# Will this change to a Trainium2 kernel pass its check?

The kernel runs 3 model parts in a row (tinystar, lstm, stablelm) on the 8 cores of one Trainium2 chip. It is written with Tile and Bass and kept as a source tree under src/, which a build step joins into one file. The check builds it, runs it in the instruction-level simulator with the race detector on, and compares the outputs with a reference. The source before the change passes.

## The change

~~~diff
--- a/src/common/exchange.py
+++ b/src/common/exchange.py
@@ -2,18 +2,21 @@
 from concourse.libnrt import ArmIdentity, PhysicalAddress, logical_to_physical_core_id
 from concourse.replica_groups import get_dma_mask_from_physical
 from src.common.types import CORES, GROUP
-def route_to_first(arm):
-    rank = arm.logical % CORES
-    phys = logical_to_physical_core_id(arm.logical - rank, arm.node_id_4)
-    first = PhysicalAddress.from_phys(phys, arm.node_id_4)
-    return rank, first.pnc, first.rid, get_dma_mask_from_physical(arm.pa.phys, first.phys)
+def route(arm, to):
+    phys = logical_to_physical_core_id(arm.logical - arm.logical % CORES + to, arm.node_id_4)
+    target = PhysicalAddress.from_phys(phys, arm.node_id_4)
+    return target.pnc, target.rid, get_dma_mask_from_physical(arm.pa.phys, target.phys)
 def arriving_on_first():
     sums = {}
     for k in range(128):
-        rank, _, _, mask = route_to_first(arm := ArmIdentity(k, n=128))
-        sums.setdefault(arm.logical - rank, []).append(bin(mask).count("1"))
+        _, _, mask = route(arm := ArmIdentity(k, n=128), 0)
+        sums.setdefault(arm.logical - arm.logical % CORES, []).append(bin(mask).count("1"))
     (total,) = {sum(counts) for counts in sums.values()}
     return total
+def arriving_from_partner():
+    arms = [ArmIdentity(k, n=128) for k in range(128)]
+    (count,) = {bin(route(arm, arm.logical % CORES ^ 1)[2]).count("1") for arm in arms}
+    return count
 class Exchange:
     def __init__(self, core, outs=(), firsts=(), stream=None):
         self.core, self.outs, self.firsts, self.left = core, list(outs), list(firsts), len(outs) + len(firsts)
@@ -38,16 +41,34 @@
     def send_to_first(self, parts):
         cc = self.collective
         for arm in self.core.tc.SwitchCoreId([mybir.EngineType.Pool], n=128):
-            rank, pid, routing_id, mask = route_to_first(arm)
-            route = dict(pid=pid, routing_id=routing_id, dma_engine_mask=mask)
+            rank = arm.logical % CORES
+            pid, routing_id, mask = route(arm, 0)
             for n, mine in parts.items():
                 recv, local = cc.sems[2 * (len(self.outs) + n) : 2 * (len(self.outs) + n) + 2]
-                cc.remote_dma(self.firsts[n][1](rank), mine, remote_sem=recv, local_sem=local, **route)
+                at = dict(pid=pid, routing_id=routing_id, dma_engine_mask=mask)
+                cc.remote_dma(self.firsts[n][1](rank), mine, remote_sem=recv, local_sem=local, **at)
                 cc.wait_inc(local, bin(mask).count("1"), acquire_for_writing=[mine])
                 if rank == 0:
                     cc.wait_inc(recv, arriving_on_first(), acquire=[self.firsts[n][0]])
         for _ in parts:
             self._sent()
+class PairExchange:
+    def __init__(self, core, outs):
+        self.core, self.outs, self.left = core, list(outs), len(outs)
+        self.manager = core.tc.collective(replica_groups=GROUP, shared_outs=self.outs, sems=2 * self.left, stream="first", alternate_barrier_sems=True)
+        self.collective = self.manager.__enter__()
+    def send(self, mine, part):
+        cc = self.collective
+        recv, local = cc.sems[2 * part : 2 * part + 2]
+        for arm in self.core.tc.SwitchCoreId([mybir.EngineType.Pool], n=128):
+            pid, routing_id, mask = route(arm, arm.logical % CORES ^ 1)
+            cc.remote_dma(self.outs[part], mine, remote_sem=recv, local_sem=local, pid=pid, routing_id=routing_id, dma_engine_mask=mask)
+        sent = cc.wait_inc(local, arriving_from_partner(), acquire_for_writing=[mine])
+        arrived = cc.wait_inc(recv, arriving_from_partner(), acquire=[self.outs[part]])
+        self.left -= 1
+        if not self.left:
+            self.manager.__exit__(None, None, None)
+        return sent, arrived
 def store_on_first(core, engine, out, source):
     engine.dma_start(out=out, in_=source, cond=core.pid < 1)
 
--- a/src/common/plan.py
+++ b/src/common/plan.py
@@ -24,8 +24,9 @@
     *lstm.FIXED,
     *stablelm.FIXED,
 ])
-KEYS = lay(RING, [("ring", SLOT * SLOTS)])
+KEYS = lay(RING, [("ring", SLOT * (SLOTS + 1))])
 WORK = lay(KEYS, [("keys", 65536)])
+lay(RING + SLOT * SLOTS, tinystar.IN_RING, KEYS)
 lay(WORK, tinystar.WORK)
 lay(WORK, lstm.WORK + stablelm.WORK)
 GAP = RING + stablelm.GAP
--- a/src/common/ring.py
+++ b/src/common/ring.py
@@ -1,3 +1,3 @@
 SLOT = 9216
-SLOTS = 8
+SLOTS = 7
 
--- a/src/late.py
+++ b/src/late.py
@@ -1,7 +1,7 @@
 from src.stablelm.layer import Attention
 from src.tinystar import handover
 LATE = """
-    d0 r0 d1 k2  r1 p0 d2 k1  s r2 d3 k1 b1 b1  r3 b3 b1 b1 k2 b1 o d4 p2 r4 k4 d5 p3 r5 k4 b1  b1 p4 b1 b1
+    d0 r0 d1 k2  r1 p0 d2 k1  s r2 d3 k1 b1 b1  r3 b3 b1 b1 k2 b1 o d4 p2 r4 k4 d5 p3 r5 k3 b1  b1 p4 b1 b1
     b1 d6 m6 y b2 p5  d7 r7 p6 v c b1 p7
 """
 def late_layers(core, lstm, keys, angles, y0, outs):
--- a/src/loads.py
+++ b/src/loads.py
@@ -12,13 +12,16 @@
     kv1, q1, o1, up1, down1 = tinystar.loads(ins, 1)
     return [
         kv0, q0,
-        Gate("kv0"), o0, *up0, *down0[:2], kv1, *down0[2:], q1, *keys[:2],
-        Gate("kv1+"), o1, *up1, *down1, w_in, w_back, keys[2],
-        Gate("xt"), lstm_o, *keys[3:5], sq,
+        Gate("kv0"), o0, *up0, *down0,
+        Gate("h0"), kv1, q1, o1,
+        Gate("sums0"), up1[0],
+        Gate("kv1"), up1[1], *down1, w_in, w_back, keys[0],
+        Gate("h1"), *keys[1:4],
+        Gate("xt"), lstm_o, *keys[4:6], sq,
         Gate("state0"), sk,
-        Gate("state1"), keys[5],
-        Gate("state2"), sv, *keys[6:8],
-        Gate("state3"), *keys[8:12],
+        Gate("state1"), keys[6],
+        Gate("state2"), sv, *keys[7:9],
+        Gate("state3"), *keys[9:12],
         Gate("state4"), *keys[12:], *values[0:2],
         Gate("state5"), so, *values[2:],
     ]
--- a/src/main.py
+++ b/src/main.py
@@ -3,6 +3,9 @@
 def input_shard_spec():
     columns = (None, ALL)
     return {
+        "tinystar_w_up": (None, None, "hbm"),
+        "tinystar_b_up": (None, "hbm"),
+        "tinystar_w_down": (None, "hbm", None),
         "lstm_w_o": columns,
         "lstm_b_o": (ALL,),
         "stablelm_w_q": columns,
--- a/src/schedule.py
+++ b/src/schedule.py
@@ -41,6 +41,8 @@
                 first.append(lstm_weights.turn_gate_biases(core, "up"))
             elif norm == "a1":
                 core.stable_gains.turn("total")
+            elif norm == "m1":
+                keys.turn_groups(1, "SS")
         x, lstm_input = tinystar.run(core, x, load_rest, idle)
         y0 = handover.round_output(core, x)
         lstm_input.send_first(y0)
--- a/src/tinystar/config.py
+++ b/src/tinystar/config.py
@@ -4,7 +4,7 @@
 KT = WIDTH // 128
 HEADS, HEAD = 12, 64
 PAIRS = HEADS // 2
-HIDDEN = 3072
+HIDDEN = 3072 // 2
 EPS = 1e-5
 SCALE = 0.125
 PHASES, PHASE_TOKENS = 4, 32
--- a/src/tinystar/ffn.py
+++ b/src/tinystar/ffn.py
@@ -1,52 +1,52 @@
+from src.common.exchange import PairExchange
 from src.common.matmul import accumulate
-from src.common.pipe import pipe
 from src.common.types import ACT, ALU, BF16, F32, P
 from src.tinystar.config import HIDDEN, KT, TOKENS, WIDTH
 from src.tinystar.output import HALVES
+from src.tinystar.weights import CHUNKS
 BLOCKS = HIDDEN // P
 PER_BANK = 3
-BANKS = 4
-def up(core, body, i, h, weights, hid, banks, group):
-    nc, bank = core.nc, banks[group % BANKS]
-    body.wait("tensor", "scalar", PER_BANK * (group + 1 - BANKS))
-    for n in range(PER_BANK):
-        j = PER_BANK * group + n
-        columns = weights[j // KT][:].rearrange("p k (q j) -> p k j q", j=KT)[:, :, j % KT, :]
-        last = accumulate(nc, bank[:, n, :], [(columns[:, k, :], h[:, k, :]) for k in range(KT)])
-    body.wait("scalar", "tensor", body.step("tensor", last))
-    for n in range(PER_BANK):
-        j = PER_BANK * group + n
-        bias = core.gains.at("b_up", HIDDEN // WIDTH * i + j // KT, j % KT)
-        body.step("scalar", nc.scalar.activation(hid[:, j, :], bank[:, n, :], ACT.Gelu_apprx_tanh, bias=bias))
-def down(core, body, i, weights, hid, bank, x, lo, hi, first):
+def open_exchange(core, i):
+    h = core.arena.tile("h_in", [P, KT, TOKENS], BF16, name=f"h_in{i}")
+    sums = core.arena.tile("partial_in", [P, WIDTH], F32, name=f"partial_in{i}")
+    return PairExchange(core, [h[:], sums[:]]), h, sums
+def up(core, i, h, weights, hid, role):
     nc = core.nc
-    for k in range(BLOCKS):
-        if first and k % PER_BANK == 0:
-            body.wait("tensor", "scalar", k + PER_BANK)
-        last = nc.tensor.matmul(bank[:], hid[:, k, :], weights[k // KT][:, k % KT, lo:hi], start=k == 0, stop=False)
-        if not first and k % KT == KT - 1:
-            body.step("tensor", last)
-            body.finished("tensor", weights[k // KT])
-    ones, bias = core.consts.ones[0:1, 0:TOKENS], core.rows.at("b_down", WIDTH * i + lo, hi - lo)
-    last = nc.tensor.matmul(bank[:], ones, bias, start=False, stop=True)
-    body.wait("vector", "tensor", body.step("tensor", last))
-    body.step("vector", nc.vector.tensor_tensor(x[:, lo:hi], x[:, lo:hi], bank[:], ALU.add))
-def feed_forward(core, i, x, h):
-    arena = core.arena
-    hid = arena.tile("hid", [P, BLOCKS, TOKENS], BF16, name=f"hid{i}")
-    ups = [core.stream.get(f"up{i}{j}", ahead=0) for j in range(HIDDEN // WIDTH)]
-    downs = [core.stream.get(f"down{i}{j}", ahead=0) for j in range(HIDDEN // WIDTH)]
-    banks = [arena.bank("up", [P, PER_BANK, TOKENS], F32, turn=n, name=f"up{i}_bank{n}") for n in range(BANKS)]
-    sums = [arena.bank("queries", [P, WIDTH // 2], F32, turn=n, name=f"down{i}_bank{n}") for n in range(2)]
-    with pipe(core, f"ffn{i}") as body:
-        for group in range(BLOCKS // PER_BANK):
-            up(core, body, i, h, ups, hid, banks, group)
-            if group % 2:
-                body.finished("tensor", ups[group // 2])
-        for n, (lo, hi) in enumerate(HALVES):
-            down(core, body, i, downs, hid, sums[n], x, lo, hi, n == 0)
-        body.finished("tensor", h, hid, core.consts.ones, core.rows.tile)
-        body.finished("scalar", core.gains.tile, *banks)
-        body.finished("vector", x, *sums)
+    for group in range(BLOCKS // PER_BANK):
+        bank = core.arena.bank(role, [P, PER_BANK, TOKENS], F32, turn=group, name=f"{role}{i}_bank{group}")
+        blocks = range(PER_BANK * group, PER_BANK * (group + 1))
+        for j in blocks:
+            columns = weights[j // KT][:].rearrange("p k (q j) -> p k j q", j=KT)[:, :, j % KT, :]
+            accumulate(nc, bank[:, j % PER_BANK, :], [(columns[:, k, :], h[:, k, :]) for k in range(KT)])
+        for j in blocks:
+            bias = core.gains.at("b_up", CHUNKS * i + j // KT, j % KT)
+            nc.scalar.activation(hid[:, j, :], bank[:, j % PER_BANK, :], ACT.Gelu_apprx_tanh, bias=bias)
+def down(core, i, weights, hid, role, half, bias=False):
+    lo, hi = HALVES[half]
+    bank = core.arena.bank(role, [P, WIDTH // 2], F32, turn=half, name=f"{role}{i}_bank{half}")
+    pairs = [(hid[:, k, :], weights[k // KT][:, k % KT, lo:hi]) for k in range(BLOCKS)]
+    if bias:
+        pairs.insert(0, (core.consts.ones[0:1, 0:TOKENS], core.rows.at("b_down", WIDTH * i + lo, hi - lo)))
+    accumulate(core.nc, bank[:], pairs)
+    return bank
+def feed_forward(core, i, x, h, exchange, h_in, sums_in):
+    arena, nc = core.arena, core.nc
+    core.stream.open(f"h{i}", exchange.send(h[:], 0))
+    own, other = (arena.tile("hid", [P, BLOCKS, TOKENS], BF16, at=3072 * n, name=f"hid{i}{n}") for n in range(2))
+    ups = [core.stream.get(f"up{i}{j}", ahead=0) for j in range(CHUNKS)]
+    downs = [core.stream.get(f"down{i}{j}", ahead=0) for j in range(CHUNKS)]
     core.stream.run_ahead(4)
+    up(core, i, h, ups, own, "up")
+    up(core, i, h_in, ups, other, "up_in")
+    partial = arena.tile("partial", [P, WIDTH], F32, name=f"partial{i}")
+    for half, copy in enumerate((nc.vector.tensor_copy, nc.scalar.copy)):
+        lo, hi = HALVES[half]
+        copy(partial[:, lo:hi], down(core, i, downs, other, "down_in", half)[:])
+    core.stream.open(f"sums{i}", exchange.send(partial[:], 1))
+    banks = [down(core, i, downs, own, "down", half, bias=True) for half in range(2)]
+    core.stream.run_ahead(4)
+    for half, (lo, hi) in enumerate(HALVES):
+        nc.vector.tensor_tensor(x[:, lo:hi], x[:, lo:hi], banks[half][:], ALU.add)
+        if half == 0:
+            nc.vector.tensor_tensor(x[:], x[:], sums_in[:], ALU.add)
 
--- a/src/tinystar/layer.py
+++ b/src/tinystar/layer.py
@@ -5,7 +5,7 @@
 from src.tinystar.config import HEAD, HEADS, LAYERS, TOKENS, WIDTH
 from src.tinystar.handover import Input
 from src.tinystar.project import keys_and_values, normed, queries
-from src.tinystar.ffn import feed_forward
+from src.tinystar.ffn import feed_forward, open_exchange
 from src.tinystar.output import attention_output
 def load_tokens(core, ins):
     raw = core.arena.tile("x_first", [P, WIDTH], BF16, name="x_first")
@@ -35,21 +35,22 @@
             core.nc.scalar.copy(x[:], raw[:])
             qt, kt = padded(core)
         keys_and_values(core, i, h, every, exchange)
+        exchange, h_in, sums_in = open_exchange(core, i)
         core.warm(3, "turn_keys")
         queries(core, i, h, qt)
         attention = Attention(core, i, qt, kt)
         if i == 0:
             core.consts.cast("step", "spread", "split")
-            core.stream.start("up01")
+            core.stream.start("up00")
             load_rest()
         attention.take(every)
         mix = attention.run()
         attention_output(core, i, x, mix)
+        idle(f"m{i}")
+        h = normed(core, x, i, "g_m", "b_m", f"m{i}")
+        feed_forward(core, i, x, h, exchange, h_in, sums_in)
         if i == LAYERS - 1:
             lstm_input = Input(core)
-        idle(f"m{i}")
-        h = normed(core, x, i, "g_m", "b_m", f"m{i}")
-        feed_forward(core, i, x, h)
         idle(f"a{i + 1}")
     return x, lstm_input
 
--- a/src/tinystar/plan.py
+++ b/src/tinystar/plan.py
@@ -13,6 +13,7 @@
     ("rows", 9728),
     ("wkv", 1536),
 ]
+IN_RING = [("h_in", 1536), ("partial", 3072), ("partial_in", 3072)]
 SHARED = {"const_raw": "hid", "kv": "mixed", "x_first": "mix", "gains_rows": "x", "y0t": "hid"}
 BANKS = {
     "wide": (0, 2, 2),
@@ -21,5 +22,8 @@
     "narrow": (4, 1, 3),
     "total": (7, 1, 1),
     "up": (4, 1, 4),
+    "up_in": (0, 1, 4),
+    "down_in": (4, 1, 2),
+    "down": (6, 1, 2),
 }
 
~~~

## Review

The diff shrinks the ring to seven slots, puts h_in, partial and partial_in into the freed slot, and adds a second exchange per layer. This look asks where SLOTS, KEYS, RING, WORK and the lay calls are defined and which other files place tiles relative to them.

~~~text
$ grep -rnE 'SLOTS?\b|\bRING\b|\bKEYS\b|\bWORK\b|\bGAP\b|lay\(|IN_RING|SHARED|PairExchange|Exchange\(|HIDDEN|CHUNKS' src
src/tinystar/handover.py:17:        self.exchange = Exchange(core, [self.out(0)])
src/tinystar/handover.py:43:    Exchange(core, firsts=[(rows[:, :], lambda rank: slots[rank])]).send_to_first({0: y0[:]})
src/tinystar/config.py:7:HIDDEN = 3072
src/tinystar/layer.py:31:        exchange = Exchange(core, [every[:]])
src/tinystar/plan.py:1:WORK = [
src/tinystar/plan.py:16:SHARED = {"const_raw": "hid", "kv": "mixed", "x_first": "mix", "gains_rows": "x", "y0t": "hid"}
src/tinystar/weights.py:3:from src.tinystar.config import HEAD, HIDDEN, KT, WIDTH
src/tinystar/weights.py:4:CHUNKS = HIDDEN // WIDTH
src/tinystar/weights.py:16:    for j in range(CHUNKS):
src/tinystar/weights.py:22:    up = ins["tinystar_b_up"][:, :].rearrange("l (u n) -> (l u) n", u=CHUNKS)
src/tinystar/ffn.py:4:from src.tinystar.config import HIDDEN, KT, TOKENS, WIDTH
src/tinystar/ffn.py:6:BLOCKS = HIDDEN // P
src/tinystar/ffn.py:19:        bias = core.gains.at("b_up", HIDDEN // WIDTH * i + j // KT, j % KT)
src/tinystar/ffn.py:37:    ups = [core.stream.get(f"up{i}{j}", ahead=0) for j in range(HIDDEN // WIDTH)]
src/tinystar/ffn.py:38:    downs = [core.stream.get(f"down{i}{j}", ahead=0) for j in range(HIDDEN // WIDTH)]
src/common/stream.py:2:from src.common.ring import SLOT, SLOTS
src/common/stream.py:39:            spot, at = "ring", self.slot % SLOTS * SLOT
src/common/plan.py:1:from src.common.ring import SLOT, SLOTS
src/common/plan.py:9:def lay(first, table, limit=SBUF_BYTES):
src/common/plan.py:16:RING = lay(0, [
src/common/plan.py:27:KEYS = lay(RING, [("ring", SLOT * SLOTS)])
src/common/plan.py:28:WORK = lay(KEYS, [("keys", 65536)])
src/common/plan.py:29:lay(WORK, tinystar.WORK)
src/common/plan.py:30:lay(WORK, lstm.WORK + stablelm.WORK)
src/common/plan.py:31:GAP = RING + stablelm.GAP
src/common/plan.py:32:lay(GAP, stablelm.EARLY, GAP + stablelm.GAP_BYTES)
src/common/plan.py:33:lay(GAP, stablelm.LATE, GAP + stablelm.GAP_BYTES)
src/common/plan.py:34:for table in (tinystar.SHARED, stablelm.SHARED):
src/common/ring.py:1:SLOT = 9216
src/common/ring.py:2:SLOTS = 8
src/lstm/step.py:42:            self.exchange = Exchange(core, [self.tile[:], *more], firsts, "state")
src/lstm/output.py:25:    exchange = Exchange(core, [rows[:].rearrange("s r t u -> s r (t u)")], stream="rows")
src/lstm/plan.py:2:WORK = [
src/stablelm/plan.py:2:WORK = [
src/stablelm/plan.py:12:SHARED = {"weight_sums": "smix_all", "y2_mine": "v_new", "smix": "spread_max"}
src/stablelm/plan.py:14:GAP, GAP_BYTES = 16384, 20480
~~~

The grep placed the ring and keys layout at src/common/plan.py 16 to 34 and the slot choice at src/common/stream.py 39. This look asks, from the stream.py hit, how a load picks its slot, what it waits for before overwriting, and how a Gate blocks and opens.

~~~text
$ cat -n src/common/stream.py | sed -n '1,80p'
1	from src.common.order import wait_for
2	from src.common.ring import SLOT, SLOTS
3	from src.common.types import BF16
4	SEMAPHORES = 12
5	IN_FLIGHT = 4
6	RUN = 4608
7	class Load:
8	    def __init__(self, name, shape, parts, spot=None, at=0, run=RUN):
9	        self.name, self.shape, self.parts, self.spot, self.at, self.run = name, shape, parts, spot, at, run
10	class Gate:
11	    def __init__(self, name):
12	        self.name = name
13	class Stream:
14	    def __init__(self, core, items):
15	        self.core, self.items, self.next, self.slot, self.count = core, list(items), 0, 0, 0
16	        self.landed = [core.tc.alloc_semaphore(f"landed{i}") for i in range(SEMAPHORES)]
17	        self.tiles, self.marks, self.gate, self.sections = {}, {}, None, []
18	    def open(self, name, marks):
19	        self.marks[name], self.marks[name + "+"] = marks
20	    def start(self, name):
21	        while name not in self.tiles:
22	            self._step()
23	    def run_ahead(self, count):
24	        for _ in range(count):
25	            if self.next == len(self.items) or (isinstance(self.items[self.next], Gate) and self.items[self.next].name not in self.marks):
26	                return
27	            self._step()
28	    def get(self, name, ahead=4):
29	        self.start(name)
30	        self.run_ahead(ahead)
31	        return self.tiles[name]
32	    def _step(self):
33	        item, core = self.items[self.next], self.core
34	        self.next += 1
35	        if isinstance(item, Gate):
36	            self.gate = self.marks[item.name]
37	            return
38	        if item.spot is None:
39	            spot, at = "ring", self.slot % SLOTS * SLOT
40	            self.slot += 1
41	        else:
42	            spot, at = item.spot, item.at
43	        tile = core.arena.tile(spot, item.shape, BF16, at=at, name=f"w_{item.name}")
44	        landed = self.landed[self.count % SEMAPHORES]
45	        self.count += 1
46	        done = {(landed, 16 * len(item.parts)): [tile[:]]}
47	        with core.tc.tile_critical(name=f"load_{item.name}", done=done) as section:
48	            for pick, source in item.parts:
49	                core.nc.sync.dma_start(out=pick(tile), in_=source, max_dma_last_dim=item.run).then_inc(landed, 16)
50	        if self.gate is not None:
51	            wait_for(core.tc, section, self.gate.ins.name, "bulk loads wait for the exchange")
52	        self.sections.append(section)
53	        if len(self.sections) > IN_FLIGHT:
54	            wait_for(core.tc, section, self.sections[-1 - IN_FLIGHT].name, "an exchange queues behind loads in flight")
55	        self.tiles[item.name] = tile
56	def whole(tile):
57	    return tile[:]
~~~

src/common/stream.py 32 to 55 gives each load that carries no spot of its own the next ring slot modulo SLOTS, and a Gate reads self.marks at line 36, so a mark must exist by then. This look, from the diff's hunk in src/loads.py, asks which loads precede each Gate.

~~~text
$ cat -n src/loads.py | sed -n '1,40p'
1	from src.common.stream import Gate
2	from src.lstm import weights as lstm
3	from src.stablelm import cache
4	from src.stablelm import weights as stablelm
5	from src.tinystar import weights as tinystar
6	def bulk(core, ins):
7	    keys = [cache.key_load(ins, g) for g in range(16)]
8	    values = [cache.value_load(ins, g) for g in range(16)]
9	    w_in, w_back, lstm_o = lstm.loads(ins, core.pid)
10	    sq, sk, sv, so = stablelm.loads(ins)
11	    kv0, q0, o0, up0, down0 = tinystar.loads(ins, 0)
12	    kv1, q1, o1, up1, down1 = tinystar.loads(ins, 1)
13	    return [
14	        kv0, q0,
15	        Gate("kv0"), o0, *up0, *down0[:2], kv1, *down0[2:], q1, *keys[:2],
16	        Gate("kv1+"), o1, *up1, *down1, w_in, w_back, keys[2],
17	        Gate("xt"), lstm_o, *keys[3:5], sq,
18	        Gate("state0"), sk,
19	        Gate("state1"), keys[5],
20	        Gate("state2"), sv, *keys[6:8],
21	        Gate("state3"), *keys[8:12],
22	        Gate("state4"), *keys[12:], *values[0:2],
23	        Gate("state5"), so, *values[2:],
24	    ]
~~~

The grep showed that src/common/plan.py 16 to 34 lays the ring, keys and the stablelm gap by offset. This look asks, from the diff's hunk there, which byte offsets h_in, partial, partial_in and the stablelm gap tiles receive.

~~~text
$ cat -n src/common/plan.py | sed -n '1,60p'
1	from src.common.ring import SLOT, SLOTS
2	from src.lstm import plan as lstm
3	from src.stablelm import plan as stablelm
4	from src.tinystar import plan as tinystar
5	SBUF_BYTES = 192 * 1024
6	BANK_BYTES = 2048
7	SPOTS = {}
8	BANKS = tinystar.BANKS | lstm.BANKS | stablelm.BANKS
9	def lay(first, table, limit=SBUF_BYTES):
10	    for name, size in table:
11	        assert name not in SPOTS and first % 32 == 0, name
12	        SPOTS[name] = (first, size)
13	        first += size
14	    assert first <= limit, f"{table[-1][0]} ends at {first}, {first - limit} bytes too far"
15	    return first
16	RING = lay(0, [
17	    ("fixed", 32),
18	    ("consts", 2688),
19	    ("gains", 384),
20	    ("stable_gains", 128),
21	    ("angles", 32),
22	    ("rows_late", 2560),
23	    ("small", 1024),
24	    *lstm.FIXED,
25	    *stablelm.FIXED,
26	])
27	KEYS = lay(RING, [("ring", SLOT * SLOTS)])
28	WORK = lay(KEYS, [("keys", 65536)])
29	lay(WORK, tinystar.WORK)
30	lay(WORK, lstm.WORK + stablelm.WORK)
31	GAP = RING + stablelm.GAP
32	lay(GAP, stablelm.EARLY, GAP + stablelm.GAP_BYTES)
33	lay(GAP, stablelm.LATE, GAP + stablelm.GAP_BYTES)
34	for table in (tinystar.SHARED, stablelm.SHARED):
35	    for spot, owner in table.items():
36	        SPOTS[spot] = SPOTS[owner]
~~~

src/common/plan.py 31 to 33 lays stablelm EARLY and LATE over the ring from ring offset 16384 for 20480 bytes, and loads.py has named gates whose openers are not yet seen. This look asks which loads have their own spots, who opens and starts the stream, and where the arena is defined.

~~~text
$ grep -rnE 'Load\(|stream\.(open|start|get|run_ahead)|run_ahead|def (tile|bank|turn|idle)\b|class Arena|ring"|b_up|b_down|w_up|w_down|sharing|input_shard' src
src/main.py:3:def input_shard_spec():
src/tinystar/handover.py:29:        self.core.stream.open("xt", self.send(0, self.exchange, 0))
src/tinystar/output.py:6:    w, nc = core.stream.get(f"o{i}"), core.nc
src/tinystar/layer.py:43:            core.stream.start("up01")
src/tinystar/project.py:21:    w = core.stream.get(f"kv{i}")
src/tinystar/project.py:29:    core.stream.open(f"kv{i}", exchange.send(mine[:], "R (j m) f -> S (R m) j f", sizes={"m": 16}))
src/tinystar/project.py:32:    w = core.stream.get(f"q{i}")
src/tinystar/weights.py:9:    kv = Load(f"kv{i}", [P, KT, 2 * HEAD], [
src/tinystar/weights.py:13:    q = Load(f"q{i}", [P, KT, WIDTH], [(whole, spread(w["q"]))])
src/tinystar/weights.py:14:    o = Load(f"o{i}", [P, KT, WIDTH], [(whole, w["o"].rearrange("(k p) n -> p k n", p=P))])
src/tinystar/weights.py:18:        ups.append(Load(f"up{i}{j}", [P, KT, WIDTH], [(whole, spread(w["up"][:, cut]))]))
src/tinystar/weights.py:19:        downs.append(Load(f"down{i}{j}", [P, KT, WIDTH], [(whole, spread(w["down"][cut, :]))]))
src/tinystar/weights.py:22:    up = ins["tinystar_b_up"][:, :].rearrange("l (u n) -> (l u) n", u=CHUNKS)
src/tinystar/weights.py:23:    return [(k, ins[f"tinystar_{k}"][:, :]) for k in ("g_a", "b_a", "g_m", "b_m")] + [("b_up", up)]
src/tinystar/weights.py:26:    return [(k, flat(k)) for k in ("b_k", "b_v", "b_q", "b_o", "b_down")]
src/tinystar/ffn.py:19:        bias = core.gains.at("b_up", HIDDEN // WIDTH * i + j // KT, j % KT)
src/tinystar/ffn.py:30:    ones, bias = core.consts.ones[0:1, 0:TOKENS], core.rows.at("b_down", WIDTH * i + lo, hi - lo)
src/tinystar/ffn.py:37:    ups = [core.stream.get(f"up{i}{j}", ahead=0) for j in range(HIDDEN // WIDTH)]
src/tinystar/ffn.py:38:    downs = [core.stream.get(f"down{i}{j}", ahead=0) for j in range(HIDDEN // WIDTH)]
src/tinystar/ffn.py:51:    core.stream.run_ahead(4)
src/tinystar/attend.py:12:    def bank(self, role, shape, dtype, name):
src/tinystar/attend.py:80:    def turn(self, b):
src/schedule.py:22:        core.stream.start("q0")
src/schedule.py:38:        def idle(norm):
src/common/arena.py:2:class Arena:
src/common/arena.py:8:    def tile(self, spot, shape, dtype, at=0, name=None):
src/common/arena.py:14:    def bank(self, role, shape, dtype, turn=0, name=None):
src/common/stream.py:23:    def run_ahead(self, count):
src/common/stream.py:30:        self.run_ahead(ahead)
src/common/stream.py:39:            spot, at = "ring", self.slot % SLOTS * SLOT
src/common/plan.py:27:KEYS = lay(RING, [("ring", SLOT * SLOTS)])
src/common/vectors.py:11:    def turn(self, role):
src/lstm/step.py:46:        self.core.stream.open(f"state{self.t}", self.exchange.send(mine[:], "R p f -> S p R f", part=self.part))
src/lstm/output.py:28:    core.stream.open("rows", exchange.send(flat, "R (c j) f -> S (j c) R f", sizes={"c": 8}))
src/lstm/layer.py:12:        self.w_in, self.w_back, self.w_o = stream.get("w_in"), stream.get("w_back"), stream.get("lstm_o")
src/lstm/layer.py:25:            self.core.stream.open(f"state{t}", self.input.send(ahead, following.exchange, 1))
src/lstm/layer.py:37:            self.core.stream.run_ahead(20)
src/lstm/weights.py:12:        Load("w_in", [P, KT, 4, P], gate_blocks(ins["lstm_w_in"], pid), "ring", WEIGHTS["w_in"]),
src/lstm/weights.py:13:        Load("w_back", [P, KT, 4, P], gate_blocks(ins["lstm_w_back"], pid), "ring", WEIGHTS["w_back"]),
src/lstm/weights.py:14:        Load("lstm_o", [P, KT, P], [(whole, ins["lstm_w_o"][:, :].rearrange("(k p) n -> p k n", p=P))], "ring", WEIGHTS["lstm_o"]),
(51 lines in all)
~~~

src/lstm/weights.py 12 to 14 puts w_in, w_back and lstm_o at fixed offsets WEIGHTS inside the ring, so they may now lie beside or over h_in, partial and partial_in at ring offset 7 times 9216. This look, from WEIGHTS and the stablelm gap, asks for these offsets and for the spots of the keys, values and other stablelm loads.

~~~text
$ grep -rnE 'WEIGHTS|EARLY|LATE =|GAP|"(ring|keys|up|queries|hid|h_in|partial|partial_in|mixed|narrow|total|wide)"|key_load|value_load|Load\(f?"?(k|v|s)' src
src/tinystar/handover.py:22:        bank = arena.bank("narrow", [P, KT, TOKENS], BF16, turn=0, name="y0t_bank")
src/tinystar/output.py:7:    core.warm(6, "total")
src/tinystar/output.py:9:        bank = core.arena.bank("queries", [P, WIDTH // 2], F32, turn=turn, name=f"o{i}_bank{turn}")
src/tinystar/layer.py:28:    core.warm(26, "wide")
src/tinystar/layer.py:32:        before = None if i else lambda: core.gains.turn("total")
src/tinystar/project.py:13:        core.warm(7, "total")
src/tinystar/project.py:17:    turn_blocks(core, lambda k: h[:, k, :], [view[:, k, :] for k in range(KT)], "narrow", 0, tag, column(gain), column(bias))
src/tinystar/project.py:22:    bank = arena.bank("total", [P, 2 * HEAD], F32, name=f"kv{i}_bank")
src/tinystar/project.py:33:    banks = [arena.bank("wide", [P, 3, TOKENS], F32, turn=j, name=f"q{i}_bank{j}") for j in range(2)]
src/tinystar/plan.py:11:    ("mixed", 768),
src/tinystar/plan.py:12:    ("hid", 6144),
src/tinystar/plan.py:16:SHARED = {"const_raw": "hid", "kv": "mixed", "x_first": "mix", "gains_rows": "x", "y0t": "hid"}
src/tinystar/plan.py:18:    "wide": (0, 2, 2),
src/tinystar/plan.py:19:    "queries": (0, 1, 2),
src/tinystar/plan.py:21:    "narrow": (4, 1, 3),
src/tinystar/plan.py:22:    "total": (7, 1, 1),
src/tinystar/plan.py:23:    "up": (4, 1, 4),
src/tinystar/weights.py:8:    w = {k: ins[f"tinystar_w_{k}"][i] for k in ("q", "k", "v", "o", "up", "down")}
src/tinystar/weights.py:9:    kv = Load(f"kv{i}", [P, KT, 2 * HEAD], [
src/tinystar/weights.py:18:        ups.append(Load(f"up{i}{j}", [P, KT, WIDTH], [(whole, spread(w["up"][:, cut]))]))
src/tinystar/ffn.py:36:    hid = arena.tile("hid", [P, BLOCKS, TOKENS], BF16, name=f"hid{i}")
src/tinystar/ffn.py:39:    banks = [arena.bank("up", [P, PER_BANK, TOKENS], F32, turn=n, name=f"up{i}_bank{n}") for n in range(BANKS)]
src/tinystar/ffn.py:40:    sums = [arena.bank("queries", [P, WIDTH // 2], F32, turn=n, name=f"down{i}_bank{n}") for n in range(2)]
src/tinystar/attend.py:20:            bank = self.bank("narrow", [HEAD, 4, P], BF16, f"kt{half}")
src/tinystar/attend.py:36:        bank = self.bank("wide", [P, 8, P], F32, f"s{b}{t}")
src/tinystar/attend.py:46:        turned = self.bank("narrow", [TILES, P], BF16, f"maxt{b}")
src/tinystar/attend.py:55:        bank = self.bank("narrow", [P, ROWS], F32, f"t{b}{j}")
src/tinystar/attend.py:66:            self.total[b] = core.arena.bank("total", [P, TILES, HEAD + 1], F32, name=f"o{self.i}{b}")
src/tinystar/attend.py:77:        mixed = self.mixed[b] = core.arena.tile("mixed", [P, TILES, HEAD], BF16, at=384 * place, name=f"mixed{self.i}{b}")
src/tinystar/attend.py:82:        bank = self.bank("narrow", [HEAD, TILES, P], BF16, f"mixt{b}")
src/tinystar/attend.py:94:        self.core.warm(4, "total")
src/schedule.py:40:                first.extend(lstm_state.turn_state(core, *late[0], keys.role, "narrow"))
src/schedule.py:41:                first.append(lstm_weights.turn_gate_biases(core, "up"))
src/schedule.py:43:                core.stable_gains.turn("total")
src/common/stream.py:39:            spot, at = "ring", self.slot % SLOTS * SLOT
src/common/plan.py:27:KEYS = lay(RING, [("ring", SLOT * SLOTS)])
src/common/plan.py:28:WORK = lay(KEYS, [("keys", 65536)])
src/common/plan.py:31:GAP = RING + stablelm.GAP
src/common/plan.py:32:lay(GAP, stablelm.EARLY, GAP + stablelm.GAP_BYTES)
src/common/plan.py:33:lay(GAP, stablelm.LATE, GAP + stablelm.GAP_BYTES)
(66 lines in all)
~~~

That list was cut before the lstm and stablelm folders, so it did not show the WEIGHTS offsets or the gap tables; both remain open. This look narrows the names from src/common/plan.py and src/lstm/weights.py, and asks how the arena uses SPOTS and where key and value loads lie.

~~~text
$ grep -rnE '^(WEIGHTS|GAP|EARLY|LATE|SHARED|FIXED)\b|WEIGHTS = |SPOTS\[|SPOTS$|BANKS\[|alloc_tile|at_address|offset=|address|, "(ring|keys)"|Load\(f?"(key|value|s)|turn_groups|run_ahead\(self|cond=|wait_inc|remote_dma|alternate|stream="|queue' src
src/tinystar/plan.py:16:SHARED = {"const_raw": "hid", "kv": "mixed", "x_first": "mix", "gains_rows": "x", "y0t": "hid"}
src/schedule.py:49:        keys.turn_groups(2)
src/common/arena.py:1:from src.common.plan import BANKS, BANK_BYTES, SPOTS
src/common/arena.py:9:        first, size = SPOTS[spot]
src/common/arena.py:13:        return self.sbuf.tile(shape, dtype, name=name or f"{spot}_{self.count}", offset=first + at)
src/common/arena.py:15:        first, width, slots = BANKS[role]
src/common/arena.py:19:        return self.psum.tile(shape, dtype, name=name or f"{role}_{self.count}", offset=bank * BANK_BYTES)
src/common/stream.py:23:    def run_ahead(self, count):
src/common/stream.py:54:            wait_for(core.tc, section, self.sections[-1 - IN_FLIGHT].name, "an exchange queues behind loads in flight")
src/common/plan.py:12:        SPOTS[name] = (first, size)
src/common/plan.py:31:GAP = RING + stablelm.GAP
src/common/plan.py:36:        SPOTS[spot] = SPOTS[owner]
src/common/exchange.py:20:        self.local_inc = core.nc.gpsimd.remote_dma_broadcast_local_sem_inc
src/common/exchange.py:21:        ties = {} if outs else dict(alternate_barrier_sems=True)
src/common/exchange.py:33:        inc = cc.remote_dma_broadcast_einops(out, mine, remote_sem=recv, repeat=pattern, sizes=sizes, local_sem=local)
src/common/exchange.py:34:        sent = cc.wait_inc(local, self.local_inc, acquire_for_writing=[mine])
src/common/exchange.py:35:        arrived = cc.wait_inc(recv, inc, acquire=[out])
src/common/exchange.py:45:                cc.remote_dma(self.firsts[n][1](rank), mine, remote_sem=recv, local_sem=local, **route)
src/common/exchange.py:46:                cc.wait_inc(local, bin(mask).count("1"), acquire_for_writing=[mine])
src/common/exchange.py:48:                    cc.wait_inc(recv, arriving_on_first(), acquire=[self.firsts[n][0]])
src/common/exchange.py:52:    engine.dma_start(out=out, in_=source, cond=core.pid < 1)
src/lstm/output.py:5:EARLY = 2
src/lstm/output.py:25:    exchange = Exchange(core, [rows[:].rearrange("s r t u -> s r (t u)")], stream="rows")
src/lstm/plan.py:1:FIXED = [("state", 3072), ("cell", 768), ("state_mine", 384), ("h0", 2048), ("c0", 256), ("lstm_b_o", 256), ("gate_bias", 32)]
src/lstm/plan.py:9:WEIGHTS = {"w_in": 36864, "w_back": 45056, "lstm_o": 53248}
src/lstm/weights.py:12:        Load("w_in", [P, KT, 4, P], gate_blocks(ins["lstm_w_in"], pid), "ring", WEIGHTS["w_in"]),
src/lstm/weights.py:13:        Load("w_back", [P, KT, 4, P], gate_blocks(ins["lstm_w_back"], pid), "ring", WEIGHTS["w_back"]),
src/lstm/weights.py:14:        Load("lstm_o", [P, KT, P], [(whole, ins["lstm_w_o"][:, :].rearrange("(k p) n -> p k n", p=P))], "ring", WEIGHTS["lstm_o"]),
src/late.py:3:LATE = """
src/late.py:25:            keys.turn_groups(int(value), "SS" if attention else "VS")
src/stablelm/plan.py:1:FIXED = [("stable_gains_rows", 2048)]
src/stablelm/plan.py:12:SHARED = {"weight_sums": "smix_all", "y2_mine": "v_new", "smix": "spread_max"}
src/stablelm/plan.py:13:WEIGHTS = {"sk": 0, "sv": 8192, "so": 55296, "sq": 63488}
src/stablelm/plan.py:14:GAP, GAP_BYTES = 16384, 20480
src/stablelm/plan.py:15:EARLY = [
src/stablelm/plan.py:23:LATE = [
src/stablelm/weights.py:8:    out = [Load(f"s{k}", [P, KT, MINE], halves(k), "ring", WEIGHTS[f"s{k}"], run=512) for k in ("q", "k", "v")]
src/stablelm/weights.py:10:    return out + [Load("so", [P, KT, MINE], [(whole, o)], "ring", WEIGHTS["so"])]
src/stablelm/cache.py:11:    return Load(f"keys{g}", [P, GROUP_SEQS, 2, P], [(flat, group(ins["stablelm_k_past"], g))], "keys", 4096 * g)
src/stablelm/cache.py:13:    return Load(f"values{g}", [P, GROUP_SEQS, 2, P], [(flat, group(ins["stablelm_v_past"], g))], *values_spot(g))
(41 lines in all)
~~~

src/lstm/plan.py 9 puts w_in at ring offset 36864, where slot 4 (4 times 9216) begins, likely up11's slot; stablelm sq at 63488 overlaps h_in from 64512. src/common/arena.py 13 passes explicit offsets. This look asks how the library treats a tile allocated over a live one, and when it releases.

~~~text
$ grep -rnE 'overlap|release_(tile|after|on)|auto.?release|def (release|tile|wait_for_release|alloc)\b|[Dd]eadlock|use.after|last (use|read|access)|evict' docs
(library or docs, not printed)
~~~

The search pointed to docs/trainium-docs/programming-models/02-tile.md lines 48, 62 and 206, on placement by offset and on orders that cannot run. This look follows src/common/arena.py 13 there and asks what happens when an overlapping tile is written before a later-written read of the older tile.

~~~text
$ cat -n docs/trainium-docs/programming-models/02-tile.md | sed -n '36,72p'
(library or docs, not printed)
~~~

02-tile.md 48 says that Tile itself makes the first write of an overlapping tile wait for the last use of the tiles written before. So w_in would wait for the readers of the load in slot 4. The added turn_groups(1, "SS") in src/schedule.py belongs to src/stablelm/cache.py, likely; this look asks which load it takes and on which engines it works.

~~~text
$ cat -n src/stablelm/cache.py | sed -n '1,70p'
1	from src.common.stream import Load
2	from src.common.types import BF16, P
3	from src.stablelm.config import GROUP_SEQS
4	from src.stablelm.plan import values_spot
5	def group(cache, g):
6	    view = cache[:, :, :, :].rearrange("b h (sh sl) e -> (h sh) b (sl e)", sl=4)
7	    return view[:, g * GROUP_SEQS : (g + 1) * GROUP_SEQS, :]
8	def flat(tile):
9	    return tile[:].rearrange("p b a n -> p b (a n)")
10	def key_load(ins, g):
11	    return Load(f"keys{g}", [P, GROUP_SEQS, 2, P], [(flat, group(ins["stablelm_k_past"], g))], "keys", 4096 * g)
12	def value_load(ins, g):
13	    return Load(f"values{g}", [P, GROUP_SEQS, 2, P], [(flat, group(ins["stablelm_v_past"], g))], *values_spot(g))
14	class Keys:
15	    def __init__(self, core, role):
16	        self.core, self.tiles, self.role = core, [], role
17	    def turn(self, engines="VS"):
18	        core, nc, g = self.core, self.core.nc, len(self.tiles)
19	        tile = core.stream.get(f"keys{g}", ahead=1)
20	        self.tiles.append(tile)
21	        for half in range(2):
22	            bank = core.arena.bank(self.role, [P, 4, 2, P], BF16, turn=half, name=f"keys_bank{g}{half}")
23	            for b in range(4):
24	                for a in range(2):
25	                    nc.tensor.transpose(bank[:, b, a, :], tile[:, 4 * half + b, a, :], core.consts.eye[:])
26	            copy = nc.vector.tensor_copy if engines[half] == "V" else nc.scalar.copy
27	            copy(tile[:, 4 * half : 4 * half + 4, :, :], bank[:])
28	    def turn_groups(self, n, engines="VS"):
29	        for _ in range(n):
30	            self.turn(engines)
~~~

src/stablelm/cache.py 19 to 27 takes keys0 and transposes it on the tensor engine, so at m1 this precedes up11's matmuls in written order. 02-tile.md line 206, listed by the earlier search, speaks of written orders that cannot run. This look asks whether Tile may reorder instructions of one engine and escape the wait.

~~~text
$ cat -n docs/trainium-docs/programming-models/02-tile.md | sed -n '178,226p'
(library or docs, not printed)
~~~

02-tile.md 184, 202 and 205 say that inside a manual_schedule region, and only there, each listed engine (every engine, without engines=) keeps the written order, so a wait holds up what follows it on that engine. Whether w_in ahead of keys0 on the sync queue blocks depends on this. This look asks where src/ uses it, and where idle and keys are called.

~~~text
$ grep -rnE 'manual_schedule|EngineType\.|TileContext\(|scheduler|def wait_for|add_manual_dep|idle\(|keys = |keys\.turn|Keys\(|norm ==|stream\.get\(f"o|tc = |def values_spot|priority|WIDTH = |^WIDTH' src
src/tinystar/config.py:3:WIDTH = 768
src/tinystar/output.py:6:    w, nc = core.stream.get(f"o{i}"), core.nc
src/tinystar/layer.py:50:        idle(f"m{i}")
src/tinystar/layer.py:53:        idle(f"a{i + 1}")
src/schedule.py:19:        stack.enter_context(tc.manual_schedule())
src/schedule.py:37:        keys = Keys(core, "turn_keys")
src/schedule.py:38:        def idle(norm):
src/schedule.py:39:            if norm == "m0":
src/schedule.py:42:            elif norm == "a1":
src/schedule.py:49:        keys.turn_groups(2)
src/common/arena.py:4:        self.tc = tc
src/common/order.py:3:def wait_for(tc, later, earlier, reason):
src/common/order.py:4:    tc.add_manual_dep(later, earlier, SYNC, reason=reason)
src/common/exchange.py:40:        for arm in self.core.tc.SwitchCoreId([mybir.EngineType.Pool], n=128):
src/lstm/config.py:2:WIDTH = 1024
src/late.py:25:            keys.turn_groups(int(value), "SS" if attention else "VS")
src/loads.py:7:    keys = [cache.key_load(ins, g) for g in range(16)]
src/stablelm/config.py:2:WIDTH = 2048
src/stablelm/plan.py:33:def values_spot(group):
~~~

src/schedule.py 19 enters manual_schedule() without engines, so each engine inside keeps the written order, and src/tinystar/output.py 6 takes o1 with the default ahead of 4. The verdict is on whether the build finds the cycle between w_in, the load in slot 4 and keys0 and stops.

## Verdict

1. The change cuts SLOTS to 7, halves the up and down loads, and queues up11, down10, down11, w_in, w_back, keys0 behind Gate kv1. Idle m1 now transposes keys0 before feed_forward(1).
2. By stream.py 39, slot 4 starts at 4 x 9216 = 36864, exactly w_in's fixed offset (lstm/plan.py 9). The load that holds it is likely one of feed_forward(1)'s.
3. After kv1 opens, q1's get runs ahead over the gate, up11, down10, down11; o1's get (output.py 6) takes w_in, w_back, keys0. Before the change, w_in followed the feed-forward's gets.
4. Tile makes w_in's first write wait for that load's last use (02-tile.md 48): likely in the matmuls of feed_forward(1).
5. manual_schedule() (schedule.py 19) keeps each engine's order. On sync, keys0 stands behind w_in (stream.py 49). On tensor, the keys0 transposes (cache.py 25) at idle m1 stand before those matmuls. w_in waits for those matmuls, the matmuls for the transposes, the transposes for keys0, keys0 for w_in: a cycle. This weighs most and fires.
6. sq (63488) overlaps h_in, partial and partial_in (from 64512); line 48 adds the waits, and sq follows Gate xt. Semaphores of the pair exchange and the PSUM banks stay open, weighed as less, since the cycle stops the build first.

Forecast: deadlock.

## The check

~~~text
tile_stack_tinystar_lstm_stablelm.py: 44 modules, 1549 lines
E   concourse.bass_interp.DeadlockException: Deadlock detected!
E   Tile w_w_in_1674 (needed by I-5583, InstRemoteWaitInc from src/common/stream.py:47) is waiting for a slot of tag 'offset=52576 bytes=8192 bufs=1 align_bytes=32' of pool 'arena' (bufs=1); live tiles on the bytes of that tag's free slots: w_down11_1331.
E   If tiles on the same bytes must be live at the same time, give one of them other bytes, for example with offset= or a larger ring window.
Core 0 deadlocked waiting for tile slot w_w_in_1674 (space=SB, bytes=1048576, tag=Some("offset=52576 bytes=8192 bufs=1 align_bytes=32_arena_95")) in I-5583
(cores stuck: [0]; every core's waits and its program are in check.log)
1 failed
~~~

## Finding the cause

The check's answer: the build stops with a deadlock in Tile's scheduler, w_in waiting for bytes that the live tile down11 holds, while a note before the verdict guessed up11. This look, from that message, asks which instructions on each engine of core 0 wait, and for what, in check.log.

~~~text
$ grep -rnE 'wait|stuck|live|tile slot|w_in|down1|up1|keys' check.log
3:Core 0, ins I-5584, InstNoOp from src/common/stream.py:47 deadlocked waiting for instruction I-5583, InstRemoteWaitInc from src/common/stream.py:47 to start in instruction I-5584
4:Core 0, ins I-1676, BassTileCriticalSection from src/common/stream.py:47 deadlocked waiting for instruction I-5583, InstRemoteWaitInc from src/common/stream.py:47 to start in instruction I-1676
5:Core 0, ins I-1676, BassTileCriticalSection from src/common/stream.py:47 deadlocked waiting for instruction I-5584, InstNoOp from src/common/stream.py:47 to start in instruction I-1676
6:Core 0, ins I-1681, InstRemoteWaitInc from src/common/stream.py:47 deadlocked waiting for instruction I-5583, InstRemoteWaitInc from src/common/stream.py:47 to complete in instruction I-1681
7:Core 0, ins I-1681, InstRemoteWaitInc from src/common/stream.py:47 deadlocked waiting for instruction I-1676, BassTileCriticalSection from src/common/stream.py:47 to start in instruction I-1681
8:Core 0, ins I-5585, InstNoOp from src/common/stream.py:47 deadlocked waiting for instruction I-1681, InstRemoteWaitInc from src/common/stream.py:47 to start in instruction I-5585
9:Core 0, ins I-5585, InstNoOp from src/common/stream.py:47 deadlocked waiting for instruction I-1676, BassTileCriticalSection from src/common/stream.py:47 to start in instruction I-5585
10:Core 0, ins I-5586, InstRemoteWaitInc from src/common/stream.py:47 deadlocked waiting for instruction I-1681, InstRemoteWaitInc from src/common/stream.py:47 to complete in instruction I-5586
11:Core 0, ins I-5586, InstRemoteWaitInc from src/common/stream.py:47 deadlocked waiting for instruction I-5584, InstNoOp from src/common/stream.py:47 to start in instruction I-5586
12:Core 0, ins I-5586, InstRemoteWaitInc from src/common/stream.py:47 deadlocked waiting for instruction I-5585, InstNoOp from src/common/stream.py:47 to start in instruction I-5586
13:Core 0, ins I-5588, InstRemoteWaitInc from src/common/stream.py:47 deadlocked waiting for instruction I-5586, InstRemoteWaitInc from src/common/stream.py:47 to start in instruction I-5588
14:Core 0, ins I-5589, InstNoOp from src/common/stream.py:47 deadlocked waiting for instruction I-5586, InstRemoteWaitInc from src/common/stream.py:47 to start in instruction I-5589
15:Core 0, ins I-5589, InstNoOp from src/common/stream.py:47 deadlocked waiting for instruction I-5588, InstRemoteWaitInc from src/common/stream.py:47 to start in instruction I-5589
16:Core 0, ins I-5589, InstNoOp from src/common/stream.py:47 deadlocked waiting for instruction I-5585, InstNoOp from src/common/stream.py:47 to start in instruction I-5589
17:Core 0, ins I-1684, BassTileCriticalSection from src/common/stream.py:47 deadlocked waiting for instruction I-5588, InstRemoteWaitInc from src/common/stream.py:47 to start in instruction I-1684
18:Core 0, ins I-1684, BassTileCriticalSection from src/common/stream.py:47 deadlocked waiting for instruction I-5589, InstNoOp from src/common/stream.py:47 to start in instruction I-1684
[cut]
~~~

The message names down11 on w_in's bytes at 52576, not up11 as guessed. This look, from the loads hunk, asks in which order src/loads.py now lists the loads.

~~~text
$ cat -n src/loads.py | sed -n '6,30p'
6	def bulk(core, ins):
7	    keys = [cache.key_load(ins, g) for g in range(16)]
8	    values = [cache.value_load(ins, g) for g in range(16)]
9	    w_in, w_back, lstm_o = lstm.loads(ins, core.pid)
10	    sq, sk, sv, so = stablelm.loads(ins)
11	    kv0, q0, o0, up0, down0 = tinystar.loads(ins, 0)
12	    kv1, q1, o1, up1, down1 = tinystar.loads(ins, 1)
13	    return [
14	        kv0, q0,
15	        Gate("kv0"), o0, *up0, *down0,
16	        Gate("h0"), kv1, q1, o1,
17	        Gate("sums0"), up1[0],
18	        Gate("kv1"), up1[1], *down1, w_in, w_back, keys[0],
19	        Gate("h1"), *keys[1:4],
20	        Gate("xt"), lstm_o, *keys[4:6], sq,
21	        Gate("state0"), sk,
22	        Gate("state1"), keys[6],
23	        Gate("state2"), sv, *keys[7:9],
24	        Gate("state3"), *keys[9:12],
25	        Gate("state4"), *keys[12:], *values[0:2],
26	        Gate("state5"), so, *values[2:],
27	    ]
~~~

src/loads.py 18 lists w_in, w_back and keys[0] behind down1. The place of down11 is unclear; this look asks whether tinystar weights give any load its own spot.

~~~text
$ cat -n src/tinystar/weights.py | sed -n '1,30p'
1	from src.common.stream import Load, whole
2	from src.common.types import P
3	from src.tinystar.config import HEAD, HIDDEN, KT, WIDTH
4	CHUNKS = HIDDEN // WIDTH
5	def spread(ap):
6	    return ap.rearrange("(p k) n -> p k n", p=P)
7	def loads(ins, i):
8	    w = {k: ins[f"tinystar_w_{k}"][i] for k in ("q", "k", "v", "o", "up", "down")}
9	    kv = Load(f"kv{i}", [P, KT, 2 * HEAD], [
10	        (lambda t: t[:, :, 0:HEAD], spread(w["k"])),
11	        (lambda t: t[:, :, HEAD : 2 * HEAD], spread(w["v"])),
12	    ], spot="wkv")
13	    q = Load(f"q{i}", [P, KT, WIDTH], [(whole, spread(w["q"]))])
14	    o = Load(f"o{i}", [P, KT, WIDTH], [(whole, w["o"].rearrange("(k p) n -> p k n", p=P))])
15	    ups, downs = [], []
16	    for j in range(CHUNKS):
17	        cut = slice(j * WIDTH, (j + 1) * WIDTH)
18	        ups.append(Load(f"up{i}{j}", [P, KT, WIDTH], [(whole, spread(w["up"][:, cut]))]))
19	        downs.append(Load(f"down{i}{j}", [P, KT, WIDTH], [(whole, spread(w["down"][cut, :]))]))
20	    return kv, q, o, ups, downs
21	def column_vectors(ins):
22	    up = ins["tinystar_b_up"][:, :].rearrange("l (u n) -> (l u) n", u=CHUNKS)
23	    return [(k, ins[f"tinystar_{k}"][:, :]) for k in ("g_a", "b_a", "g_m", "b_m")] + [("b_up", up)]
24	def row_vectors(ins):
25	    flat = lambda k: ins[f"tinystar_{k}"][:, :].rearrange("l n -> (l n)").unsqueeze(0)
26	    return [(k, flat(k)) for k in ("b_k", "b_v", "b_q", "b_o", "b_down")]
~~~

The down11 tile is named by the message; its offset was not yet seen. This look, from the message's tile names, asks for the offsets of down11 and up11 in check.log.

~~~text
$ grep -rnE 'w_(up1|down1|w_in|w_back|keys0)|slot of tag' check.log
18048:Core 0 deadlocked waiting for tile slot w_w_in_1674 (space=SB, bytes=1048576, tag=Some("offset=52576 bytes=8192 bufs=1 align_bytes=32_arena_95")) in instruction I-5583
19781:I-1244:  SP DMACopy out=[sym_ap(w_up10_1241)] in=[sym_ap(tinystar_w_up)] queue=qSPDynamicHW mode=Copy oob_is_err=True cce_op=AluOpType.bypass single_packet=False ant_dge_precooked=False  update:S[landed10]+=16 layer=timed_kernel
19784:I-1324:  SP DMACopy out=[sym_ap(w_up11_1321)] in=[sym_ap(tinystar_w_up)] queue=qSPDynamicHW mode=Copy oob_is_err=True cce_op=AluOpType.bypass single_packet=False ant_dge_precooked=False  update:S[landed11]+=16 layer=timed_kernel
19787:I-1329:  SP DMACopy out=[sym_ap(w_down10_1326)] in=[sym_ap(tinystar_w_down)] queue=qSPDynamicHW mode=Copy oob_is_err=True cce_op=AluOpType.bypass single_packet=False ant_dge_precooked=True  update:S[landed0]+=16 layer=timed_kernel
19790:I-1334:  SP DMACopy out=[sym_ap(w_down11_1331)] in=[sym_ap(tinystar_w_down)] queue=qSPDynamicHW mode=Copy oob_is_err=True cce_op=AluOpType.bypass single_packet=False ant_dge_precooked=True  update:S[landed1]+=16 layer=timed_kernel
19793:I-1677:  SP DMACopy out=[sym_ap(w_w_in_1674), R64[SP_bcreg0_lo:SP_bcreg0_hi]] in=[sym_ap(lstm_w_in), R64[SP_bcreg0_lo:SP_bcreg0_hi]] queue=qSPDynamicHW mode=Copy oob_is_err=True cce_op=AluOpType.bypass single_packet=False ant_dge_precooked=True  update:S[landed2]+=16 layer=timed_kernel
19794:I-1678:  SP DMACopy no_sync_deps=[I-1677] out=[sym_ap(w_w_in_1674), R64[SP_bcreg0_lo:SP_bcreg0_hi]] in=[sym_ap(lstm_w_in), R64[SP_bcreg0_lo:SP_bcreg0_hi]] queue=qSPDynamicHW mode=Copy oob_is_err=True cce_op=AluOpType.bypass single_packet=False ant_dge_precooked=True  update:S[landed2]+=16 layer=timed_kernel
19795:I-1679:  SP DMACopy no_sync_deps=[I-1678] out=[sym_ap(w_w_in_1674), R64[SP_bcreg0_lo:SP_bcreg0_hi]] in=[sym_ap(lstm_w_in), R64[SP_bcreg0_lo:SP_bcreg0_hi]] queue=qSPDynamicHW mode=Copy oob_is_err=True cce_op=AluOpType.bypass single_packet=False ant_dge_precooked=True  update:S[landed2]+=16 layer=timed_kernel
19796:I-1680:  SP DMACopy no_sync_deps=[I-1679] out=[sym_ap(w_w_in_1674), R64[SP_bcreg0_lo:SP_bcreg0_hi]] in=[sym_ap(lstm_w_in), R64[SP_bcreg0_lo:SP_bcreg0_hi]] queue=qSPDynamicHW mode=Copy oob_is_err=True cce_op=AluOpType.bypass single_packet=False ant_dge_precooked=True  update:S[landed2]+=16 layer=timed_kernel
19799:I-1685:  SP DMACopy out=[sym_ap(w_w_back_1682), R64[SP_bcreg0_lo:SP_bcreg0_hi]] in=[sym_ap(lstm_w_back), R64[SP_bcreg0_lo:SP_bcreg0_hi]] queue=qSPDynamicHW mode=Copy oob_is_err=True cce_op=AluOpType.bypass single_packet=False ant_dge_precooked=True  update:S[landed3]+=16 layer=timed_kernel
19800:I-1686:  SP DMACopy no_sync_deps=[I-1685] out=[sym_ap(w_w_back_1682), R64[SP_bcreg0_lo:SP_bcreg0_hi]] in=[sym_ap(lstm_w_back), R64[SP_bcreg0_lo:SP_bcreg0_hi]] queue=qSPDynamicHW mode=Copy oob_is_err=True cce_op=AluOpType.bypass single_packet=False ant_dge_precooked=True  update:S[landed3]+=16 layer=timed_kernel
[cut]
~~~

The kv loads lie in wkv (src/tinystar/weights.py 12), so no kv takes a ring slot; down11, not up11, lies at slot 4. The guess of up11 was wrong, while the cycle is the same. This run asks whether loading keys0 first cures it.

The message names w_in, waiting for bytes of the live tile down11. kv0 and kv1 lie in wkv (src/tinystar/weights.py 12), so the ring loads q0, o0, up00, up01, down00, down01, q1, o1, up10, up11, down10, down11 take slots 0 to 6, then 0 to 4; down11 lies at 4 x 9216 = 36864, w_in's fixed offset. src/loads.py 18, set by the change, puts w_in and w_back between down1 and keys[0]. On sync, keys0 stands behind w_in, which waits for down11's last use in feed_forward(1). On tensor, the keys0 transposes (src/stablelm/cache.py 25) stand before that use, in the order fixed by manual_schedule() at src/schedule.py 19. Moving both loads behind keys[1:4] has run_ahead after the downs take them.

~~~diff
--- a/src/loads.py
+++ b/src/loads.py
@@ -15,8 +15,8 @@
         Gate("kv0"), o0, *up0, *down0,
         Gate("h0"), kv1, q1, o1,
         Gate("sums0"), up1[0],
-        Gate("kv1"), up1[1], *down1, w_in, w_back, keys[0],
-        Gate("h1"), *keys[1:4],
+        Gate("kv1"), up1[1], *down1, keys[0],
+        Gate("h1"), *keys[1:4], w_in, w_back,
         Gate("xt"), lstm_o, *keys[4:6], sq,
         Gate("state0"), sk,
         Gate("state1"), keys[6],
~~~

The build likely finds no cycle any more: keys0 loads before feed_forward(1), and w_in and w_back are written after the matmuls that read down11. The simulator then likely runs and the check passes; the pair exchange's semaphores were not read, so a semaphore race stays possible.

~~~text
tile_stack_tinystar_lstm_stablelm.py: 44 modules, 1549 lines
Relative error of output 0 in the simulator: 4.515e-03
Relative error of output 1 in the simulator: 4.834e-03
Relative error of output 2 in the simulator: 5.906e-03
1 passed
~~~

## Why

In src/loads.py the change queued w_in and w_back between down1 and keys[0]. w_in's fixed ring offset, 36864, is the start of slot 4, where down11 lay, still to be read by feed_forward(1). On the sync queue keys0 stood behind w_in; on the tensor engine the keys0 transposes, added at idle m1, were written before those reads, inside the manual_schedule() of src/schedule.py 19. The build stopped with w_in waiting on down11's bytes. With both loads moved behind keys[1:4] the check passed; the runs do not separate w_in's part from w_back's.

With w_in queued ahead of keys0, and the keys0 transposes written before feed_forward(1)'s matmuls, the build failed; with w_in's load written after those matmuls, before the change and in the patch, the check passed.

Read before the verdict: src/common/stream.py:1-80, src/loads.py:1-40, src/common/plan.py:1-60, docs/trainium-docs/programming-models/02-tile.md:36-72, src/stablelm/cache.py:1-70, docs/trainium-docs/programming-models/02-tile.md:178-226.
